# Will this change to a Trainium2 kernel pass its check?

The kernel runs 3 model parts in a row (whispe, codegen350, persimmon) on the 8 cores of one Trainium2 chip. It is written with Tile and Bass and kept as a source tree under src/, which a build step joins into one file. The check builds it, runs it in the instruction-level simulator with the race detector on, and compares the outputs with a reference. The source before the change passes.

## The change

~~~diff
--- a/src/codegen350/ffn.py
+++ b/src/codegen350/ffn.py
@@ -5,13 +5,12 @@
 from src.common.stream import landed
 NUMBER = {(0, 0): 12, (1, 0): 14, (1, 1): 16, (0, 1): 18}
 GELUS = {0: (14, 20), 1: (16, 18)}
-def up(K, b, pair):
-    mem = K.mem
+def up(K, b, pair, tiles=(0, 1)):
     if (b, pair) == (0, 0):
         for j in range(4):
             K.pe.wait_ge(*landed(K, load(f"wu{j}")))
-    for e in range(2):
-        ffn.up(K, NUMBER[b, pair] + e, 2 * pair + e, mem.wu2, CHUNKS, lambda c: quadnorm.gathered(K, b, c))
+    for e in tiles:
+        ffn.up(K, NUMBER[b, pair] + e, 2 * pair + e, K.mem.wu2, CHUNKS, lambda c: quadnorm.gathered(K, b, c))
 def gelu(K, b, pair):
     K.act.wait_ge(K.sem.dn, 12)
     for e in range(2):
@@ -43,6 +42,8 @@
     S, mem, i = K.sem, K.mem, ROUND[b]
     if (n, T) == (0, 0):
         K.pe.wait_ge(S.mg, i + 1)
+    if (i, n, T) == (3, 1, 0):
+        K.pe.wait_ge(S.ex, 24)
     hidden, mixed_rows = terms(K, b)
     ffn.down(K, i, n, T, mixed_rows if n == 0 else hidden + mixed_rows, start=n > 0)
     sent = [((S.sent_p0, 64), (S.sent_p1, 32))[b]] if n == 0 else []
@@ -50,7 +51,4 @@
 def deal(K, b, n):
     S, mem, i, half = K.sem, K.mem, ROUND[b], slice(512 * n, 512 * n + 512)
     ffn.deal(K, i, n, mem.pe[:, b, :, half], mem.part[:, b, :, half], S.r_p[i][n], (S.sent_p0, S.sent_p1)[b])
-def wait_pieces(K):
-    K.pe.wait_ge(K.sem.ea, 8)
-    K.pe.wait_ge(K.sem.ev, 8)
 
--- a/src/common/attention.py
+++ b/src/common/attention.py
@@ -12,13 +12,12 @@
         return min(2 * b + 2, self.keys // 128) if self.causal else self.keys // 128
     def first(self, b, k):
         return max(0, 128 * k - 256 * b) if self.causal else 0
-def score_half(K, A, r, b, T, banks=None):
+def score_half(K, A, r, b, T, banks=None, after=None):
     S, m, banks = K.sem, K.mem, banks or A.score_banks
     q0 = 256 * b + 128 * T
     top = q0 + 128 if A.causal else A.keys
     out = [m.bank(banks[h], 2 if A.keys > 512 else 1) for h in range(2)]
-    if banks == A.score_banks:
-        K.pe.wait_ge(S.mx, 4 * r + 2 * T)
+    K.pe.wait_ge(S.mx, 4 * r + 2 * T if after is None else after)
     spans = [(k, min(top, k + 512)) for k in range(0, top, 512)]
     for k0, k1 in spans:
         for h in range(2):
@@ -30,14 +29,16 @@
         for h in range(2):
             K.pe.matmul(out[h][:, q0:top], lhsT=m.ident[:], rhs=m.mask_qk[:], start=False, stop=True).then_inc(S.sc, 1)
     K.dve.wait_ge(S.sc, 4 * r + 2 * T + 2)
-    n = banks[1] - banks[0]
-    both = m.bank(banks[0], 2 * n).rearrange("q (h k) -> q h k", h=2)[:, :, 0:top]
+    width = 1024 if A.keys > 512 else 512
+    step = (banks[1] - banks[0]) * 512 // width
+    first = banks[0] * 512 // width
+    both = m.psum[:].rearrange("q (x k) -> q x k", k=width)[:, first : first + step + 1 : step, 0:top]
     K.dve.tensor_reduce(out=m.mcol[:, r % 2, T::2], in_=both, axis=AX.X, op=ALU.max, negate=True).then_inc(S.mx, 2)
 def maxima_row(K, A, r, b, bank=None):
     S, m, n = K.sem, K.mem, A.piece0[r]
-    out = m.bank(bank or 4 + n % 2).bitcast(BF)[64:65, 0:512]
+    out = m.bank(4 + n % 2 if bank is None else bank).bitcast(BF)[64:65, 0:512]
     K.pe.wait_ge(S.mx, 4 * r + 4)
-    if n >= 2 and not bank:
+    if n >= 2 and bank is None:
         K.pe.wait_ge(S.ex, n - 1)
     for i in range(4):
         ins = K.pe.transpose(out[:, 128 * i : 128 * i + 128], m.mcol[:, r % 2, i : i + 1], m.ident[:])
--- a/src/persimmon/loads.py
+++ b/src/persimmon/loads.py
@@ -1,7 +1,7 @@
 from src.common.exchange import HERE
 from src.common.kit import row
 FREE = 10
-BEHIND = (("r_mix0", 2), ("r_mix1", 2), ("r_h0", 2), ("r_h1", 2), ("r_h2", 2), ("r_p01", 2), ("r_h3", 2), ("r_h4", 8))
+BEHIND = (("r_mix0", 3), ("r_mix1", 3), ("r_h4", 16))
 def loads(K):
     S, m, w = K.sem, K.mem, lambda n: K.ins["persimmon_" + n]
     wu = w("w_up").rearrange("(f j p u) n -> p (f j) u n", f=2, j=4, u=2)
--- a/src/schedule.py
+++ b/src/schedule.py
@@ -58,7 +58,7 @@
     attention.score_half(K, A, 0, 0, 0)
     K.pe.wait_ge(K.sem.qe, 9)
     consts.warm(K, 8, 4)
-    attention.score_half(K, A, 0, 0, 1, banks=(4, 6))
+    attention.score_half(K, A, 0, 0, 1, banks=(4, 6), after=0)
     attention.maxima_row(K, A, 0, 0)
     attention.score_half(K, A, 1, 1, 0)
     vectors.later_vectors(K)
@@ -85,39 +85,39 @@
                 if b == 0:
                     K.pe.wait_ge(K.sem.colv, 2)
                 attention.maxima_row(K, A, b + 1, b + 1, bank=7)
-            if b == 2 and k == 0:
-                quadnorm.combine(K, 0)
-                oproj.finish(K, 0)
-            if b == 2 and k == 3:
-                quadnorm.turn(K, 0, 0)
-            if b and k == 4:
-                oproj.turn(K, b - 1)
-            if b and k == 5:
-                oproj.project(K, b - 1)
+            if (b, k) == (2, 2):
+                oproj.turn(K, 0)
+            if (b, k) == (2, 3):
+                oproj.project(K, 0)
         attention.values(K, A, b, b, 4)
         attention.values(K, A, b, b, 5)
         if b == 0:
             exchange.wait_hello(K)
         oproj.deal_mix(K, b)
+def whispe_ffn(K):
+    quadnorm.combine(K, 0)
+    oproj.finish(K, 0)
+    oproj.turn(K, 1)
+    quadnorm.turn(K, 0, 0)
+    oproj.project(K, 1)
     quadnorm.combine(K, 1)
-    consts.warm(K, 16, 0)
-def whispe_ffn(K):
+    oproj.finish(K, 1)
+    consts.warm(K, 12, 0)
     for m in range(4):
         ffn1.up(K, 0, m)
         if m == 1:
-            oproj.finish(K, 1)
+            quadnorm.turn(K, 1, 1)
+            oproj.turn(K, 2)
         if m == 2:
-            quadnorm.turn(K, 1, 1)
-    oproj.turn(K, 2)
+            oproj.project(K, 2)
     ffn1.down_first(K, 0)
-    oproj.project(K, 2)
+    quadnorm.combine(K, 2)
+    oproj.finish(K, 2)
     pieces1(K, 0)
     deal1(K, 0)
-    quadnorm.combine(K, 2)
-    oproj.finish(K, 2)
     for m in range(4):
         ffn1.up(K, 1, m)
-        if m == 1:
+        if m == 0:
             quadnorm.turn(K, 2, 2)
     ffn1.down_first(K, 1)
     pieces1(K, 1)
@@ -144,52 +144,66 @@
         ffn1.deal(K, b, n)
 def codegen(K):
     A = second.HEADS
-    heads2(K, 0)
+    qkv2.project(K, 0)
+    qkv2.take(K, 0)
     quadnorm.turn(K, 4, 1)
+    qkv2.rotate(K, 0)
+    qkv2.turn_values(K, 0)
+    ffn2.up(K, 0, 0)
+    ffn2.gelu(K, 0, 0)
+    K.pool.wait_ge(*quadnorm.arrived(K, 4))
     deal1(K, 2)
+    heads2(K, 1)
     out1.send(K, 0)
     out1.send(K, 1)
-    ffn2.up(K, 0, 0)
-    ffn2.gelu(K, 0, 0)
-    heads2(K, 1)
     for pair in range(2):
         ffn2.up(K, 1, pair)
         ffn2.gelu(K, 1, pair)
     K.act.preload_act_table_set("exp_and_others")
     qkv2.wait_heads(K)
     attention.score_half(K, A, 3, 1, 0)
-    ffn2.up(K, 0, 1)
+    ffn2.up(K, 0, 1, tiles=(0,))
     attention.score_half(K, A, 3, 1, 1)
+    ffn2.up(K, 0, 1, tiles=(1,))
+    attention.maxima_row(K, A, 3, 1)
     out1.add(K, 2)
-    attention.maxima_row(K, A, 3, 1)
-    for k in range(4):
-        attention.piece(K, A, 3, 1, k)
-        if k:
-            attention.values(K, A, 3, 1, k - 1)
+    attention.piece(K, A, 3, 1, 0)
+    attention.piece(K, A, 3, 1, 1)
+    K.pe.wait_ge(K.sem.ge, 18)
+    K.pe.wait_ge(K.sem.yq, 3)
+    attention.score_half(K, A, 4, 0, 0, banks=(0, 6))
+    attention.piece(K, A, 3, 1, 2)
+    attention.values(K, A, 3, 1, 0)
+    attention.piece(K, A, 3, 1, 3)
+    attention.values(K, A, 3, 1, 1)
+    attention.score_half(K, A, 4, 0, 1, banks=(0, 6))
+    attention.values(K, A, 3, 1, 2)
     attention.values(K, A, 3, 1, 3)
     ffn2.mixed(K, 1)
+    attention.maxima_row(K, A, 4, 0, bank=0)
     ffn2.down_first(K, 1)
+    attention.piece(K, A, 4, 0, 0)
+    attention.piece(K, A, 4, 0, 1)
     ffn2.turn_mix(K, 1)
     pieces2(K, 1)
     out1.send(K, 2)
-    ffn2.wait_pieces(K)
-    attention.score_half(K, A, 4, 0, 0)
-    attention.score_half(K, A, 4, 0, 1)
-    attention.maxima_row(K, A, 4, 0)
-    out2.add(K, 1)
-    norm3.read(K)
-    attention.piece(K, A, 4, 0, 0)
-    attention.piece(K, A, 4, 0, 1)
-    quadnorm.combine(K, 5)
-    norm3.finish(K)
     attention.values(K, A, 4, 0, 0)
     attention.values(K, A, 4, 0, 1)
     ffn2.mixed(K, 0)
-    quadnorm.turn(K, 5, 2)
-    ffn2.turn_mix(K, 0)
     ffn2.gelu(K, 0, 1)
     ffn2.down_first(K, 0)
-    pieces2(K, 0)
+    ffn2.turn_mix(K, 0)
+    out2.add(K, 1)
+    norm3.read(K)
+    for T in range(2):
+        ffn2.down(K, 0, 0, T)
+    quadnorm.combine(K, 5)
+    norm3.finish(K)
+    ffn2.down(K, 0, 1, 0)
+    quadnorm.turn(K, 5, 2)
+    ffn2.down(K, 0, 1, 1)
+    for n in range(2):
+        ffn2.deal(K, 0, n)
     out2.send(K, 1)
 def heads2(K, b):
     qkv2.project(K, b)
~~~

## Review

The diff reorders the calls in src/schedule.py around oproj.turn, oproj.project, quadnorm.combine and quadnorm.turn, and adds whispe_ffn steps. This look reads the old schedule from the first hunk on. Which calls stood between the old oproj.turn, oproj.project, combine and finish calls, and in which order do the whispe and codegen parts follow each other?

~~~text
$ cat -n src/schedule.py | sed -n '50,129p'
50	    keep(K, 1)
51	    qkv.project(K, 2)
52	    keep(K, 2)
53	    exchange.hello(K)
54	    tables.widen(K)
55	    K.pe.wait_ge(K.sem.hev, 20)
56	    K.pe.wait_ge(K.sem.hevv, 4)
57	    K.pe.wait_ge(K.sem.qe, 8)
58	    attention.score_half(K, A, 0, 0, 0)
59	    K.pe.wait_ge(K.sem.qe, 9)
60	    consts.warm(K, 8, 4)
61	    attention.score_half(K, A, 0, 0, 1, banks=(4, 6))
62	    attention.maxima_row(K, A, 0, 0)
63	    attention.score_half(K, A, 1, 1, 0)
64	    vectors.later_vectors(K)
65	    tables.turn(K)
66	    K.pe.wait_ge(K.sem.aug, 12)
67	def stats(K, b):
68	    for i in (2 * b, 2 * b + 1):
69	        norm_in.stats(K, i)
70	def keep(K, b):
71	    for x in range(3):
72	        qkv.keep(K, b, x)
73	def whispe_rounds(K):
74	    A = first.HEADS
75	    ahead = {(0, 1): (1, 1), (0, 4): (2, 0), (1, 1): (2, 1)}
76	    for b in range(3):
77	        for k in range(6):
78	            attention.piece(K, A, b, b, k)
79	            if k >= 2:
80	                attention.values(K, A, b, b, k - 2)
81	            if (b, k) in ahead:
82	                r, T = ahead[b, k]
83	                attention.score_half(K, A, r, r, T)
84	            if (b, k) in ((0, 5), (1, 3)):
85	                if b == 0:
86	                    K.pe.wait_ge(K.sem.colv, 2)
87	                attention.maxima_row(K, A, b + 1, b + 1, bank=7)
88	            if b == 2 and k == 0:
89	                quadnorm.combine(K, 0)
90	                oproj.finish(K, 0)
91	            if b == 2 and k == 3:
92	                quadnorm.turn(K, 0, 0)
93	            if b and k == 4:
94	                oproj.turn(K, b - 1)
95	            if b and k == 5:
96	                oproj.project(K, b - 1)
97	        attention.values(K, A, b, b, 4)
98	        attention.values(K, A, b, b, 5)
99	        if b == 0:
100	            exchange.wait_hello(K)
101	        oproj.deal_mix(K, b)
102	    quadnorm.combine(K, 1)
103	    consts.warm(K, 16, 0)
104	def whispe_ffn(K):
105	    for m in range(4):
106	        ffn1.up(K, 0, m)
107	        if m == 1:
108	            oproj.finish(K, 1)
109	        if m == 2:
110	            quadnorm.turn(K, 1, 1)
111	    oproj.turn(K, 2)
112	    ffn1.down_first(K, 0)
113	    oproj.project(K, 2)
114	    pieces1(K, 0)
115	    deal1(K, 0)
116	    quadnorm.combine(K, 2)
117	    oproj.finish(K, 2)
118	    for m in range(4):
119	        ffn1.up(K, 1, m)
120	        if m == 1:
121	            quadnorm.turn(K, 2, 2)
122	    ffn1.down_first(K, 1)
123	    pieces1(K, 1)
124	    deal1(K, 1)
125	    out1.add(K, 0)
126	    norm2.read(K, 0)
127	    for m in range(4):
128	        ffn1.up(K, 2, m)
129	        if m == 1:
~~~

Printed lines 88 to 103 show that turn(0) and project(0) ran in round 1, before deal_mix(K, 1) at line 101, and combine(0) in round 2; the diff moves turn(0) to piece (2, 2), behind that deal_mix. From the oproj calls at lines 90 to 101: which tiles, banks, semaphores and counts do turn, project, finish and deal_mix use?

~~~text
$ cat -n src/whispe/oproj.py | sed -n '1,60p'
1	from src.common import quadnorm
2	from src.common.attention import mix
3	from src.common.exchange import HERE, deal_tokens
4	from src.common.kit import ALU, BF, quarter, rows_of
5	from src.common.stream import landed
6	from src.whispe.config import HEADS, load
7	def deal_mix(K, b):
8	    S, m = K.sem, K.mem
9	    mix(K, HEADS, b, b)
10	    K.pool.wait_ge(S.mix, b + 1)
11	    deal_tokens(K, m.mixg[:, b], m.mix[:, b], S.r_mix[b])
12	def turn(K, b):
13	    S, m = K.sem, K.mem
14	    out = m.bank(7).bitcast(BF)[:, 640:896]
15	    if b:
16	        K.pe.wait_ge(S.hs, b)
17	    else:
18	        K.pe.wait_ge(S.mq, 3)
19	    K.pe.wait_ge(S.r_mix[b], HERE)
20	    for s in range(8):
21	        ins = K.pe.transpose(out[:, 32 * s : 32 * s + 32], m.mixg[:, b, s, :], m.ident[0:32, 0:32])
22	    ins.then_inc(S.mt, 1)
23	    K.dve.wait_ge(S.mt, b + 1)
24	    K.dve.tensor_copy(out=m.mixgT[:, b % 2], in_=out.rearrange("p (s t) -> p s t", s=8)).then_inc(S.mg, 1)
25	def project(K, b):
26	    S, m, out = K.sem, K.mem, K.mem.bank(7)[:, 0:256]
27	    if b == 0:
28	        for j in range(4):
29	            K.dve.wait_ge(*landed(K, load(f"xq{j}")))
30	    K.pe.wait_ge(S.mg, b + 1)
31	    for j in range(4):
32	        K.pe.matmul(out[rows_of(j)], lhsT=m.ones[0:1, 0:32], rhs=m.bo1[0:1, quarter(j)], start=True, stop=False)
33	    for s in range(8):
34	        if b == 0 and s % 2 == 0:
35	            K.pe.wait_ge(*landed(K, load(f"wo{s // 2}")))
36	        for j in range(4):
37	            ins = K.pe.matmul(out[rows_of(j)], lhsT=m.mixgT[:, b % 2, s, :], rhs=m.wo1[:, s, quarter(j)], start=False, stop=s == 7)
38	    ins.then_inc(S.zp, 1)
39	    K.dve.wait_ge(S.zp, b + 1)
40	    K.dve.tensor_tensor(out=m.z[:, b, :], in0=out, in1=m.xq[:, b, :], op=ALU.add).then_inc(S.zc, 1)
41	    K.dve.wait_ge(S.zc, b + 1)
42	    quadnorm.read(K, b, m.z[:, b, :])
43	def finish(K, b):
44	    m = K.mem
45	    if b == 0:
46	        K.dve.wait_ge(K.sem.tq4, 2)
47	    quadnorm.finish(K, b, m.z[:, b, :], m.tableq[:, 0, :], m.tableq[:, 1, :])
~~~

Lines 14 and 26 put turn and project in bank 7, and turn(b) waits for hs at b or mq at 3 (lines 15 to 18); line 42 calls quadnorm.read and line 47 quadnorm.finish. The change shifts combine and quadnorm.turn around these. From line 42: what do read, combine, finish and turn write, send and wait for, and who raises hs?

~~~text
$ cat -n src/common/quadnorm.py | sed -n '1,75p'
1	from src.common.exchange import HERE, gather
2	from src.common.kit import ALU, BF, EPS
3	DV0 = 12
4	def chain_bank(K, q):
5	    return K.mem.bank(7 if q < 3 else 6)
6	def read(K, q, src):
7	    S, st, mv = K.sem, K.mem.stat[:, q, :], K.mem.mv[:, q, :]
8	    K.dve.bn_stats(out=st, in_=src).then_inc(S.dv, 1)
9	    K.dve.wait_ge(S.dv, DV0 + 4 * q + 1)
10	    K.dve.bn_aggr(out=mv, in_=st).then_inc(S.dv, 1)
11	    K.dve.wait_ge(S.dv, DV0 + 4 * q + 2)
12	    K.dve.scalar_tensor_tensor(out=mv[:, 1:2], in0=mv[:, 0:1], scalar=mv[:, 0:1], in1=mv[:, 1:2], op0=ALU.mult, op1=ALU.add).then_inc(S.cmb, 1)
13	def combine(K, q):
14	    S, m = K.sem, K.mem
15	    K.pe.wait_ge(S.cmb, q + 1)
16	    K.pe.matmul(chain_bank(K, q)[:, 256:258], lhsT=m.quad[:].rearrange("k j t -> k (j t)"), rhs=m.mv[:, q, :], start=True, stop=True).then_inc(S.cmo, 1)
17	def finish(K, q, src, gain=None, bias=None):
18	    S, m = K.sem, K.mem
19	    mom = chain_bank(K, q)[:, 256:258]
20	    cent, out, var, rstd = m.cent[:, q % 2, :], m.hq[:, q % 2, :], m.var[:, q : q + 1], m.rstd[:, q : q + 1]
21	    K.dve.wait_ge(S.cmo, q + 1)
22	    K.dve.tensor_scalar(out=var, in0=mom[:, 0:1], scalar1=mom[:, 0:1], scalar2=mom[:, 1:2], op0=ALU.mult, op1=ALU.subtract).then_inc(S.dv, 1)
23	    K.dve.wait_ge(S.dv, DV0 + 4 * q + 3)
24	    K.dve.tensor_scalar(out=var, in0=var, scalar1=-1.0, scalar2=EPS, op0=ALU.mult, op1=ALU.add).then_inc(S.vr, 1)
25	    K.pool.wait_ge(S.vr, q + 1)
26	    K.pool.tensor_tensor(out=rstd, in0=var, in1=m.half[:], op=ALU.pow).then_inc(S.pw, 1)
27	    if gain is not None:
28	        K.dve.scalar_tensor_tensor(out=cent, in0=src, scalar=mom[:, 0:1], in1=gain, op0=ALU.subtract, op1=ALU.mult).then_inc(S.dv, 1)
29	        K.dve.wait_ge(S.dv, DV0 + 4 * q + 4)
30	    K.dve.wait_ge(S.pw, q + 1)
31	    if q >= 2:
32	        K.dve.wait_ge(S.tq, q - 1)
33	    if gain is not None:
34	        K.dve.scalar_tensor_tensor(out=out, in0=cent, scalar=rstd, in1=bias, op0=ALU.mult, op1=ALU.add).then_inc(S.hq, 1)
35	    else:
36	        K.dve.tensor_scalar(out=out, in0=src, scalar1=mom[:, 0:1], scalar2=rstd, op0=ALU.subtract, op1=ALU.mult).then_inc(S.hq, 1)
37	def turn(K, q, slot):
38	    S, m = K.sem, K.mem
39	    out = chain_bank(K, q).bitcast(BF)[:, 640:896]
40	    K.pe.wait_ge(S.hq, q + 1)
41	    for u in range(2):
42	        t = K.pe.transpose(out[:, 128 * u : 128 * u + 128], m.hq[:, q % 2, u:256:2], m.ident[:])
43	    t.then_inc(S.tq, 1)
44	    K.act.wait_ge(S.tq, q + 1)
45	    K.act.copy(out=m.hT[:, q, :], in_=out).then_inc(S.hs, 1)
46	    K.pool.wait_ge(S.hs, q + 1)
47	    gather(K, m.every[:, slot], m.hT[:, q, :], S.r_h[q])
48	def gathered(K, slot, c):
49	    j, u = divmod(c, 2)
50	    at = 32 * (4 * u + j)
51	    return K.mem.every[:, slot, :, at : at + 32]
52	def arrived(K, q):
53	    return K.sem.r_h[q], HERE
~~~

The lines show that oproj.turn(1) waits on PE for hs at 1 (line 16), while quadnorm.turn raises hs by an ACT copy behind PE transposes (lines 40 to 45); the diff puts oproj.turn(1) ahead of quadnorm.turn(0, 0). First hazard: PE blocking itself. Which lines in src/ name hs, and does another line increment, clear or seed it?

~~~text
$ grep -rnE '\bhs\b|["'"'"']hs["'"'"']' src
src/common/fold.py:7:        K.pe.wait_ge(S.hs, f + 3 if f < 3 else f + 2)
src/common/quadnorm.py:45:    K.act.copy(out=m.hT[:, q, :], in_=out).then_inc(S.hs, 1)
src/common/quadnorm.py:46:    K.pool.wait_ge(S.hs, q + 1)
src/common/sems.py:7:    dv cmb cmo vr pw hq tq hs
src/whispe/oproj.py:16:        K.pe.wait_ge(S.hs, b)
src/persimmon/out.py:11:        K.pe.wait_ge(S.hs, 6)
~~~

The grep over src/ showed one increment of hs, at src/common/quadnorm.py line 45, and its name in src/common/sems.py line 7. What remains is whether hs is a semaphore of its own that starts at zero. This look follows that line: how are the names allocated, and do any names share a semaphore or get cleared?

~~~text
$ cat -n src/common/sems.py | sed -n '1,60p'
1	RING = 8
2	LOCAL = """
3	    st pw1 nrm tr hev hevv
4	    q qe aug
5	    sc mx mr mq s2 ex av rs mix
6	    mt mg zp zc
7	    dv cmb cmo vr pw hq tq hs
8	    up ge dn ea ev
9	    fo yq
10	    col colv tab tp4 tq4
11	    rq sw t2 r1 rr vt vtt ve
12	    gn gna re sq
13	    f3 y3
14	    sent sent_p0 sent_p1 got0 got1 got20 got21 got22 got23 fin
15	""".split()
16	REMOTE = """
17	    hello
18	    r_mix0 r_mix1 r_mix2
19	    r_h0 r_h1 r_h2 r_h3 r_h4 r_h5
20	    r_p00 r_p01 r_p10 r_p11 r_p20 r_p21 r_p30 r_p31 r_p40 r_p41
21	    r_l0 r_l1 r_l2 r_l3
22	    r_y0 r_y1 r_y2 r_y3 r_y4
23	    r_z0 r_z1 r_z2 r_z3
24	""".split()
25	class Sems:
26	    def __init__(self, tc):
27	        self.ring = [tc.alloc_semaphore(f"ring{i}") for i in range(RING)]
28	        for name in LOCAL:
29	            setattr(self, name, tc.alloc_semaphore(name))
30	        for name in REMOTE:
31	            setattr(self, name, tc.alloc_semaphore(name, fresh=True))
32	        self.got2 = [getattr(self, f"got2{n}") for n in range(4)]
33	        self.r_mix = [getattr(self, f"r_mix{b}") for b in range(3)]
34	        self.r_h = [getattr(self, f"r_h{q}") for q in range(6)]
35	        self.r_p = [[getattr(self, f"r_p{f}{n}") for n in range(2)] for f in range(5)]
36	        self.r_l = [getattr(self, f"r_l{n}") for n in range(4)]
37	        self.r_y = [getattr(self, f"r_y{f}") for f in range(5)]
38	        self.r_z = [getattr(self, f"r_z{n}") for n in range(4)]
~~~

Lines 25 to 31 give each name its own allocation, so hs is not an alias, and no clear of it appeared. The deadlock then rests on PE keeping its waits and transposes in written order. This look follows K.pe and K.sem from the diff to their definition: is K.pe the plain engine, and does any line in src/ reorder the calls or set priorities?

~~~text
$ grep -rnE '\bpe ?=|self\.pe\b|nc\.tensor|priority|reorder|wait_mode|whispe_ffn|whispe_rounds|Sems\(|tile_critical|critical' src
src/main.py:19:        K = Kit(tc, ins, outs, Arena(nc, stack), Sems(tc))
src/schedule.py:73:def whispe_rounds(K):
src/schedule.py:104:def whispe_ffn(K):
src/schedule.py:250:    with K.tc.tile_critical(name="layers", done=done):
src/schedule.py:253:        whispe_rounds(K)
src/schedule.py:254:        whispe_ffn(K)
src/common/kit.py:10:        self.pe, self.act, self.dve, self.pool, self.sp = nc.tensor, nc.scalar, nc.vector, nc.gpsimd, nc.sync
src/common/consts.py:57:        nc.tensor.transpose(out[:, 32 * v : 32 * v + 9], part, m.ident[0:9, 0:9])
~~~

src/common/kit.py line 10 makes K.pe the engine nc.tensor, and src/schedule.py lines 250 to 254 run whispe_rounds and whispe_ffn inside tile_critical. This look follows that name into docs/: does a critical block keep each engine's instructions in written order, and how is a wait that can never be met treated?

~~~text
$ grep -rnE 'tile_critical|program order|in order|deadlock' docs
(library or docs, not printed)
~~~

The grep in docs/ pointed to docs/trainium-docs/programming-models/02-tile.md: line 118 says that a critical body is raw Bass and that Tile puts no waits between its instructions. Whether an engine waits in order is left open. From the grep's line 118: do instructions stay in written order and does a written wait hold the later ones back?

~~~text
$ cat -n docs/trainium-docs/programming-models/02-tile.md | sed -n '112,160p'
(library or docs, not printed)
~~~

Lines 118 to 145 showed a raw body and, in an example, a written wait that holds GpSimd for DVE. A failure reported earlier than that PE wait would change the verdict; the BEHIND hunk is second hazard. From the diff's src/persimmon/loads.py: which loads hang on r_mix0, r_mix1 and r_h4, and over which memory?

~~~text
$ cat -n src/persimmon/loads.py | sed -n '1,60p'
1	from src.common.exchange import HERE
2	from src.common.kit import row
3	FREE = 10
4	BEHIND = (("r_mix0", 2), ("r_mix1", 2), ("r_h0", 2), ("r_h1", 2), ("r_h2", 2), ("r_p01", 2), ("r_h3", 2), ("r_h4", 8))
5	def loads(K):
6	    S, m, w = K.sem, K.mem, lambda n: K.ins["persimmon_" + n]
7	    wu = w("w_up").rearrange("(f j p u) n -> p (f j) u n", f=2, j=4, u=2)
8	    wd = w("w_down").rearrange("(k p) n -> p k n", p=128)
9	    out = [
10	        *[(m.wu3[:, c], wu[:, c // 2, c % 2]) for c in range(16)],
11	        *[
12	            (m.wd3[:, k, cols], wd[:, k, cols], (S.q, 9) if k < 6 else (S.zp, 3))
13	            for k in range(8) for cols in (slice(0, 1024), slice(1024, 2048))
14	        ],
15	        (m.bd3[:], row(w("b_down")), (S.up, 12)),
16	    ]
17	    at = FREE
18	    for name, count in BEHIND:
19	        out[at] = (*out[at], (getattr(S, name), HERE))
20	        at += count
21	    return out
~~~

Lines 4 to 21 show BEHIND hanging waits on loads 10, 12, 14 and onward before, and on 10, 13 and 16 now, so loads 12 and 14 into m.wu3 lose their BEHIND waits. Third hazard: the diff reads m.psum, printed nowhere so far. Where do wu3 and psum lie, with what placed around them?

~~~text
$ grep -rnE 'wu3|psum\b|def bank|wqkv1|wo1\b|wd3' src
src/schedule.py:249:    done = {(S.got0, 1): [K.y0[:, :]], (S.got1, 1): [K.y1[:, :]], **{(S.got2[n], 1): [K.y2[n][:, :]] for n in range(4)}, (S.fin, 2): [*(t[:] for t in m.placed), m.psum[:]]}
src/common/arena.py:17:A3, END_A3 = lay(BASE, ("wd3", [128, 8, 2048], BF))
src/common/arena.py:18:B, END_B = lay(END_A, ("wo1", [128, 8, 1024], BF), ("wu1", [128, 8, 512], BF), ("wd1", [128, 4, 1024], BF))
src/common/arena.py:29:D, END_D = lay(END_C, ("wu3", [128, 16, 1024], BF))
src/common/arena.py:50:assert A3["wd3"][2] + 6 * 4096 <= A["wq1"][2]
src/common/arena.py:55:        self.psum = stack.enter_context(nc.psum_tensor("banks", [128, 8 * 512], F32))
src/common/arena.py:63:    def bank(self, i, n=1):
src/common/arena.py:64:        return self.psum[:, 512 * i : 512 * (i + n)]
src/whispe/config.py:5:LOADS = "x0 x1 wq x2 x3 wk wv x4 x5 wo0 wo1 wo2 wo3 xq0 xq1 xq2 xq3 wu0 wu1 wd0 wd1".split()
src/whispe/loads.py:15:        *[(m.wo1[:, s : s + 2], wo[:, s : s + 2]) for s in range(0, 8, 2)],
src/whispe/qkv.py:5:def bank_qk(K, b):
src/whispe/qkv.py:7:def bank_v(K, b):
src/whispe/oproj.py:37:            ins = K.pe.matmul(out[rows_of(j)], lhsT=m.mixgT[:, b % 2, s, :], rhs=m.wo1[:, s, quarter(j)], start=False, stop=s == 7)
src/persimmon/ffn.py:15:    ffn.up(K, TILE0 + m, m, K.mem.wu3, CHUNKS, rhs)
src/persimmon/ffn.py:36:    return [(hid(K)[:, k, :], K.mem.wd3[:, k, :]) for k in range(8)]
src/persimmon/loads.py:10:        *[(m.wu3[:, c], wu[:, c // 2, c % 2]) for c in range(16)],
src/persimmon/loads.py:12:            (m.wd3[:, k, cols], wd[:, k, cols], (S.q, 9) if k < 6 else (S.zp, 3))
src/codegen350/config.py:7:LOADS = "wq wk wv wo wu0 wu1 wu2 wu3 wd0 wd1 wd2 wd3".split()
src/codegen350/ffn.py:36:        for name in ("wo", "wd0", "wd1", "wd2", "wd3"):
~~~

m.psum exists as eight banks of 512 (src/common/arena.py line 55), and wu3 is laid from END_C at line 29. Whether other tiles share its bytes is not shown yet, nor who else lies near mixgT. From those lines: does any region begin below wu3's end and overlap it, so that the removed waits would guard bytes?

~~~text
$ cat -n src/common/arena.py | sed -n '1,70p'
1	from math import prod
2	from concourse import mybir
3	from src.common.kit import BF, F32
4	BASE, TOP = 16512, 229344
5	def lay(at, *rows):
6	    plan = {}
7	    for name, shape, dtype in rows:
8	        plan[name] = (shape, dtype, at)
9	        at += (prod(shape[1:]) * (4 if dtype == F32 else 2) + 31) // 32 * 32
10	    return plan, at
11	A, END_A = lay(
12	    BASE,
13	    ("x", [128, 6, 1024], BF), ("h1", [128, 8, 768], BF),
14	    ("wq1", [128, 8, 128], BF), ("wk1", [128, 8, 128], BF), ("wv1", [128, 8, 128], BF),
15	    ("bv1", [1, 128], BF), ("bo1", [1, 1024], BF),
16	)
17	A3, END_A3 = lay(BASE, ("wd3", [128, 8, 2048], BF))
18	B, END_B = lay(END_A, ("wo1", [128, 8, 1024], BF), ("wu1", [128, 8, 512], BF), ("wd1", [128, 4, 1024], BF))
19	B2, END_B2 = lay(
20	    END_A,
21	    ("turn_q", [128, 2, 256], BF), ("turn_1", [128, 2, 256], F32), ("turn_2", [128, 2, 256], F32), ("turn_v", [128, 256], BF),
22	    ("h3", [128, 16, 256], BF), ("relu3", [128, 4, 256], F32), ("bd3", [1, 2048], BF),
23	)
24	C, END_C = lay(
25	    END_B,
26	    ("wq2", [128, 8, 128], BF), ("wk2", [128, 8, 128], BF), ("wv2", [128, 8, 128], BF),
27	    ("wo2", [128, 1024], BF), ("wu2", [128, 8, 512], BF), ("wd2", [128, 4, 1024], BF),
28	)
29	D, END_D = lay(END_C, ("wu3", [128, 16, 1024], BF))
30	E, END_E = lay(
31	    END_D,
32	    ("ident", [128, 128], BF), ("ones", [128, 128], BF), ("sel", [128, 2, 32], BF),
33	    ("quad", [128, 4, 32], F32), ("mask_qk", [128, 128], BF), ("mask_kq", [128, 128], BF),
34	    ("swap", [128, 128], BF), ("s16", [128, 16], F32), ("s32", [128, 32], F32), ("half", [128, 1], F32),
35	    ("veca", [9, 256], BF), ("vecb", [24, 256], BF), ("cola", [128, 4, 9], F32), ("colb", [128, 4, 24], F32),
36	    ("bd12", [33, 1024], BF),
37	    ("vecq", [128, 256], BF), ("spread", [128, 128], BF), ("tableq", [128, 4, 256], BF),
38	    ("cos", [128, 512], BF), ("sin", [128, 512], BF), ("rcos", [128, 4, 16], BF), ("rsin", [128, 4, 16], BF),
39	    ("stat1", [128, 6, 2, 6], F32), ("mv1", [128, 6, 2], F32), ("rstd1", [128, 6], F32),
40	    ("qn", [128, 768], BF), ("kn", [128, 768], BF), ("qa", [128, 2, 768], BF), ("ka", [128, 2, 768], BF), ("v", [128, 6, 2, 65], BF),
41	    ("mcol", [128, 2, 4], BF), ("pT", [128, 4, 2, 256], BF), ("rsum", [128, 4], F32),
42	    ("mix", [128, 5, 2, 128], BF), ("mixT", [128, 2, 256], BF), ("mixg", [32, 3, 8, 128], BF), ("mixgT", [128, 2, 8, 32], BF), ("xq", [128, 3, 256], BF), ("z", [128, 3, 256], F32),
43	    ("stat", [128, 6, 6], F32), ("mv", [128, 6, 2], F32), ("var", [128, 6], F32), ("rstd", [128, 6], F32),
44	    ("cent", [128, 2, 256], F32), ("hq", [128, 2, 256], BF), ("hT", [128, 6, 256], BF),
45	    ("every", [128, 3, 8, 256], BF), ("hid", [128, 2, 4, 256], BF), ("part", [128, 2, 2, 1024], BF), ("pe", [128, 3, 2, 1024], BF),
46	    ("y", [128, 5, 256], BF), ("y3", [128, 4, 128], BF),
47	)
48	E0, _ = lay(E["pe"][2], ("wide", [128, 2, 4, 128], BF))
49	PRELUDE = ("s16", "s32", "veca")
50	assert A3["wd3"][2] + 6 * 4096 <= A["wq1"][2]
51	assert END_A3 <= END_A and END_B2 <= END_B and END_E <= TOP, (END_A3 - END_A, END_B2 - END_B, END_E - TOP)
52	class Arena:
53	    def __init__(self, nc, stack):
54	        stack.enter_context(nc.sbuf_tensor("arena", [128, TOP - BASE], mybir.dt.uint8))
55	        self.psum = stack.enter_context(nc.psum_tensor("banks", [128, 8 * 512], F32))
56	        self.placed = []
57	        for plan in (A, A3, B, B2, C, D, E, E0):
58	            for name, (shape, dtype, at) in plan.items():
59	                t = nc.alloc_sbuf_tensor_at(name, shape, dtype, offset=at)
60	                setattr(self, name, t)
61	                if name not in PRELUDE:
62	                    self.placed.append(t)
63	    def bank(self, i, n=1):
64	        return self.psum[:, 512 * i : 512 * (i + n)]
~~~

wu3 is the one tile of region D (line 29), between END_C and END_D, and wd3's waits on S.q and S.zp remain, so the BEHIND hunk opens no overlap there. Fourth hazard: the rebuilt reduce view and mx wait in score_half run ahead of the suspected stop. From the diff's src/common/attention.py: do banks, width and mx counts for calls up to whispe_ffn keep their meaning?

~~~text
$ cat -n src/common/attention.py | sed -n '1,78p'
1	from dataclasses import dataclass
2	from src.common.kit import ACT, ALU, AX, BF, block, heads
3	SCALE = 0.125
4	@dataclass(frozen=True)
5	class Attention:
6	    keys: int
7	    causal: bool
8	    piece0: dict
9	    score_banks: tuple
10	    mix_bank: int
11	    def chunks(self, b):
12	        return min(2 * b + 2, self.keys // 128) if self.causal else self.keys // 128
13	    def first(self, b, k):
14	        return max(0, 128 * k - 256 * b) if self.causal else 0
15	def score_half(K, A, r, b, T, banks=None):
16	    S, m, banks = K.sem, K.mem, banks or A.score_banks
17	    q0 = 256 * b + 128 * T
18	    top = q0 + 128 if A.causal else A.keys
19	    out = [m.bank(banks[h], 2 if A.keys > 512 else 1) for h in range(2)]
20	    if banks == A.score_banks:
21	        K.pe.wait_ge(S.mx, 4 * r + 2 * T)
22	    spans = [(k, min(top, k + 512)) for k in range(0, top, 512)]
23	    for k0, k1 in spans:
24	        for h in range(2):
25	            last = not A.causal and k1 == top
26	            ins = K.pe.matmul(out[h][:, k0:k1], lhsT=m.qn[heads(h), q0 : q0 + 128], rhs=m.kn[heads(h), k0:k1], start=True, stop=not A.causal or k1 < top)
27	            if last:
28	                ins.then_inc(S.sc, 1)
29	    if A.causal:
30	        for h in range(2):
31	            K.pe.matmul(out[h][:, q0:top], lhsT=m.ident[:], rhs=m.mask_qk[:], start=False, stop=True).then_inc(S.sc, 1)
32	    K.dve.wait_ge(S.sc, 4 * r + 2 * T + 2)
33	    n = banks[1] - banks[0]
34	    both = m.bank(banks[0], 2 * n).rearrange("q (h k) -> q h k", h=2)[:, :, 0:top]
35	    K.dve.tensor_reduce(out=m.mcol[:, r % 2, T::2], in_=both, axis=AX.X, op=ALU.max, negate=True).then_inc(S.mx, 2)
36	def maxima_row(K, A, r, b, bank=None):
37	    S, m, n = K.sem, K.mem, A.piece0[r]
38	    out = m.bank(bank or 4 + n % 2).bitcast(BF)[64:65, 0:512]
39	    K.pe.wait_ge(S.mx, 4 * r + 4)
40	    if n >= 2 and not bank:
41	        K.pe.wait_ge(S.ex, n - 1)
42	    for i in range(4):
43	        ins = K.pe.transpose(out[:, 128 * i : 128 * i + 128], m.mcol[:, r % 2, i : i + 1], m.ident[:])
44	    ins.then_inc(S.mr, 1)
45	    K.act.wait_ge(S.mr, r + 1)
46	    K.act.copy(out=m.qa[64:65, :, block(b)], in_=out.rearrange("o (h q) -> o h q", h=2)).then_inc(S.mq, 1)
47	def piece(K, A, r, b, k):
48	    S, m, n, f = K.sem, K.mem, A.piece0[r] + k, A.first(b, k)
49	    bank = m.bank(4 + n % 2)
50	    if k == 0:
51	        K.pe.wait_ge(S.mq, r + 1)
52	    if n >= 2:
53	        K.pe.wait_ge(S.ex, n - 1)
54	    diagonal = A.causal and 128 * k >= 256 * b
55	    K.pe.matmul(bank[:, 0:256], lhsT=m.ident[:], rhs=m.qn[:, 0:256], start=True, stop=True)
56	    for h in range(2):
57	        at = 256 * h + f
58	        ins = K.pe.matmul(bank[:, at : 256 * h + 256], lhsT=m.ka[:, h, 128 * k : 128 * k + 128], rhs=m.qa[:, h, 256 * b + f : 256 * b + 256], start=True, stop=not diagonal)
59	        if diagonal:
60	            ins = K.pe.matmul(bank[:, at : at + 128], lhsT=m.ident[:], rhs=m.mask_kq[:], start=False, stop=True)
61	    ins.then_inc(S.s2, 1)
62	    K.act.wait_ge(S.s2, n + 1)
63	    if n >= 4:
64	        K.act.wait_ge(S.av, n - 3)
65	    both = bank.rearrange("k (h q) -> k h q", h=2)
66	    K.act.activation(out=m.pT[:, n % 4, :, f:256], in_=both[:, :, f:256], func=ACT.Exp, scale=SCALE).then_inc(S.ex, 1)
67	def values(K, A, r, b, k):
68	    S, m, n = K.sem, K.mem, A.piece0[r] + k
69	    bank = m.bank(A.mix_bank)
70	    K.pe.wait_ge(S.ex, n + 1)
71	    if k == 0 and r:
72	        K.pe.wait_ge(S.mix, r)
73	        if r == 4:
74	            K.pe.wait_ge(S.mg, 4)
75	    for T in range(2):
76	        if A.causal and 128 * k >= 256 * b + 128 * (T + 1):
77	            continue
78	        for h in range(2):
~~~

The last lines answer the question: for banks (4, 6) and after=0 the added wait is for zero and, if keys exceeds 512, the new view picks the same banks. So nothing read stops the kernel before whispe_ffn. Codegen hazards behind that point stay open. Does the run stop at the PE wait in oproj.turn(1)?

## Verdict

1. The diff puts oproj.turn(K, 1) in whispe_ffn after combine(0) and finish(0), but before quadnorm.turn(K, 0, 0). Before, schedule.py:91-94 ran quadnorm.turn(0, 0) at piece (2, 3) and oproj.turn(1) at (2, 4).
2. oproj.py:15-16 makes PE wait for hs at 1 in turn(1). A grep over src/ shows one increment of hs: the ACT copy at quadnorm.py:45. That copy waits for tq at q + 1 (line 44), raised by the PE transposes at lines 42-43. sems.py:28-29 gives hs its own semaphore.
3. kit.py:10 makes PE nc.tensor, and schedule.py:250-254 is one critical section of raw Bass (02-tile.md:118). PE stands at hs 1 with the transposes that lead to hs behind it: a cycle of PE, ACT and PE. This weighs most and fires.
4. The BEHIND hunk: wu3 lies alone in region D (arena.py:29), and wd3 keeps its own waits, so loads 12 and 14 overwrite nothing. Closed.
5. score_half: after=0 waits for nothing, as before for banks (4, 6); psum exists (arena.py:55). Closed for whispe.
6. The dv counts before the stop: read 0, then finish 0, as in quadnorm.py:8-29. Closed.
7. Open: the codegen use of banks 0 and 6, the ex wait at 24, removed wait_pieces and out1.send order. They lie behind the stop, so they weigh little.

Forecast: deadlock.

## The check

~~~text
tile_stack_whispe_codegen350_persimmon.py: 32 modules, 1320 lines
E   concourse.bass_interp.DeadlockException: Deadlock detected!
Core 6 deadlocked waiting for Sem137 (tq), sem=0 is_ge 1 in I-1194
Core 6 deadlocked waiting for Sem138 (hs), sem=0 is_ge 1 in I-1179
Core 6 deadlocked waiting for Sem138 (hs), sem=0 is_ge 1 in I-1196
Core 6 deadlocked waiting for Sem127 (mt), sem=1 is_ge 2 in I-1189
Core 6 deadlocked waiting for Sem183 (r_h4), sem=0 is_ge 16 in I-325
(cores stuck: [0, 1, 2, 3, 4, 5, 6, 7]; every core's waits and its program are in check.log)
1 failed
~~~

## Finding the cause

The run answered yes: on core 6, I-1179 waits for hs at 1, I-1194 for tq at 1, I-1189 for mt at 2. Engines and places of those instructions are not in the message. From its numbers: which engine holds I-1179, and does the PE program show the transposes of quadnorm.turn(0, 0) behind it?

~~~text
$ grep -rnE 'I-(1179|118[0-9]|119[0-9]|325)\b|hs\)|schedule.py' check.log
17: Core 6 deadlocked waiting for Sem137 (tq), sem=0 is_ge 1 in instruction I-1194
18: Core 6 deadlocked waiting for Sem138 (hs), sem=0 is_ge 1 in instruction I-1179
19: Core 6 deadlocked waiting for Sem138 (hs), sem=0 is_ge 1 in instruction I-1196
20: Core 6 deadlocked waiting for Sem127 (mt), sem=1 is_ge 2 in instruction I-1189
21: Core 6 deadlocked waiting for Sem183 (r_h4), sem=0 is_ge 16 in instruction I-325
64: I-1180:  PE Matmult wait:S[r_mix1]>=16 out=[dt.bfloat16@banks_set+7808:[[8192, 128], [1, 32]]] in=[dt.bfloat16@timed_kernel/ident_119_set:[[128, 32], [1, 32]], dt.bfloat16@timed_kernel/mixg_154_set+1024:[[3072, 32], [1, 128]]] start_tensor_calc=True stop_tensor_calc=True is_transpose=True tile_size=(32, 128) tile_p
65: I-1181:  PE Matmult out=[dt.bfloat16@banks_set+7840:[[8192, 128], [1, 32]]] in=[dt.bfloat16@timed_kernel/ident_119_set:[[128, 32], [1, 32]], dt.bfloat16@timed_kernel/mixg_154_set+1152:[[3072, 32], [1, 128]]] start_tensor_calc=True stop_tensor_calc=True is_transpose=True tile_size=(32, 128) tile_position=(0, 0)  lay
66: I-1182:  PE Matmult out=[dt.bfloat16@banks_set+7872:[[8192, 128], [1, 32]]] in=[dt.bfloat16@timed_kernel/ident_119_set:[[128, 32], [1, 32]], dt.bfloat16@timed_kernel/mixg_154_set+1280:[[3072, 32], [1, 128]]] start_tensor_calc=True stop_tensor_calc=True is_transpose=True tile_size=(32, 128) tile_position=(0, 0)  lay
67: I-1183:  PE Matmult out=[dt.bfloat16@banks_set+7904:[[8192, 128], [1, 32]]] in=[dt.bfloat16@timed_kernel/ident_119_set:[[128, 32], [1, 32]], dt.bfloat16@timed_kernel/mixg_154_set+1408:[[3072, 32], [1, 128]]] start_tensor_calc=True stop_tensor_calc=True is_transpose=True tile_size=(32, 128) tile_position=(0, 0)  lay
68: I-1184:  PE Matmult out=[dt.bfloat16@banks_set+7936:[[8192, 128], [1, 32]]] in=[dt.bfloat16@timed_kernel/ident_119_set:[[128, 32], [1, 32]], dt.bfloat16@timed_kernel/mixg_154_set+1536:[[3072, 32], [1, 128]]] start_tensor_calc=True stop_tensor_calc=True is_transpose=True tile_size=(32, 128) tile_position=(0, 0)  lay
69: I-1185:  PE Matmult out=[dt.bfloat16@banks_set+7968:[[8192, 128], [1, 32]]] in=[dt.bfloat16@timed_kernel/ident_119_set:[[128, 32], [1, 32]], dt.bfloat16@timed_kernel/mixg_154_set+1664:[[3072, 32], [1, 128]]] start_tensor_calc=True stop_tensor_calc=True is_transpose=True tile_size=(32, 128) tile_position=(0, 0)  lay
70: I-1186:  PE Matmult out=[dt.bfloat16@banks_set+8000:[[8192, 128], [1, 32]]] in=[dt.bfloat16@timed_kernel/ident_119_set:[[128, 32], [1, 32]], dt.bfloat16@timed_kernel/mixg_154_set+1792:[[3072, 32], [1, 128]]] start_tensor_calc=True stop_tensor_calc=True is_transpose=True tile_size=(32, 128) tile_position=(0, 0)  lay
71: I-1187:  PE Matmult out=[dt.bfloat16@banks_set+8032:[[8192, 128], [1, 32]]] in=[dt.bfloat16@timed_kernel/ident_119_set:[[128, 32], [1, 32]], dt.bfloat16@timed_kernel/mixg_154_set+1920:[[3072, 32], [1, 128]]] start_tensor_calc=True stop_tensor_calc=True is_transpose=True tile_size=(32, 128) tile_position=(0, 0)  upd
[cut]
~~~

check.log answered: I-1179 is a PE wait for hs at 1, and the PE instructions that read hq for quadnorm.turn(0, 0) come after it; ACT's I-1194 and Pool's I-1196 wait behind. This patch swaps the two calls in whispe_ffn. Does the kernel then pass, or does a codegen hazard left open above show itself?

The message names PE's I-1179, a wait for hs at 1 with hs at 0. It is line 16 of src/whispe/oproj.py in oproj.turn(K, 1), which guards bank 7, columns 640 to 896. Its increment is the ACT copy at src/common/quadnorm.py line 45, which waits for tq at 1 from the PE transposes of quadnorm.turn(K, 0, 0). These stand behind I-1179 on PE, so PE waits for itself through ACT. I-1189 on DVE waits for mt at 2 from the blocked transposes, and I-1196 on Pool for hs. I-325 on SP waits for r_h4, likely as a result. The change set it off by writing oproj.turn(K, 1) before quadnorm.turn(K, 0, 0) in whispe_ffn.

~~~diff
--- a/src/schedule.py
+++ b/src/schedule.py
@@ -97,8 +97,8 @@
 def whispe_ffn(K):
     quadnorm.combine(K, 0)
     oproj.finish(K, 0)
+    quadnorm.turn(K, 0, 0)
     oproj.turn(K, 1)
-    quadnorm.turn(K, 0, 0)
     oproj.project(K, 1)
     quadnorm.combine(K, 1)
     oproj.finish(K, 1)
~~~

The check likely passes: PE first transposes hq for round 0, ACT copies it and raises hs to 1, and turn(1) then reuses the same columns of bank 7. The codegen reordering was not traced, so a second fault there remains possible.

~~~text
tile_stack_whispe_codegen350_persimmon.py: 32 modules, 1320 lines
Relative error of output 0 in the simulator: 3.332e-03
Relative error of output 1 in the simulator: 4.742e-03
Relative error of output 2 in the simulator: 5.638e-03
1 passed
~~~

The fix was run again with one part left out at a time (lines of the changed kernel):
- src/schedule.py:100: needed; without it: E   concourse.bass_interp.DeadlockException: Deadlock detected!
- src/schedule.py:101: needed; without it: E   concourse.bass_interp.WorkerRaceCondition: Worker process crashed during simulation: 1 (exit code 1), 2 (exit code 1), 3 (exit code 1), 4 (exit code 1), 5 (exit code 1), 6 (exit code 1), 7 (exit c

## Why

In the changed `whispe_ffn` of src/schedule.py, `oproj.turn(K, 1)` stood before `quadnorm.turn(K, 0, 0)`. The first makes PE wait for `hs` at 1 (src/whispe/oproj.py line 16). The one increment of `hs` in src/ is the ACT copy at src/common/quadnorm.py line 45, behind an ACT wait for `tq` (line 44). For that copy, `tq` comes from the PE transposes of the second call, written behind PE's wait. The run stopped with `hs` at 0 in I-1179 and `tq` at 0 in I-1194, and swapping just these two calls gave 1 passed.

In the source before the change and in the version that passed, the PE transposes that lead to `hs` at 1 were written ahead of the PE wait in `oproj.turn(K, 1)`; the reverse order deadlocked.

Read before the verdict: src/schedule.py:50-129, src/whispe/oproj.py:1-60, src/common/quadnorm.py:1-75, src/common/sems.py:1-60, docs/trainium-docs/programming-models/02-tile.md:112-160, src/persimmon/loads.py:1-60, src/common/arena.py:1-70, src/common/attention.py:1-78.
